# Will this change to a Trainium2 kernel pass its check?

The kernel runs 3 model parts in a row (ast, sdxl, stablelm) on the 8 cores of one Trainium2 chip. It is written with Tile and Bass and kept as a source tree under src/, which a build step joins into one file. The check builds it, runs it in the instruction-level simulator with the race detector on, and compares the outputs with a reference. The source before the change passes.

## The change

~~~diff
--- a/src/ast/layer.py
+++ b/src/ast/layer.py
@@ -26,6 +26,7 @@
     attention.first(env, cols)
 def publish(env):
     every = env.tile("y0.all")
-    env.exchange.gather([(every[:], env.tile("y0")[:])])
+    env.exchange.clear(every)
+    env.exchange.to_first([(every[:], env.tile("y0")[:])])
     env.nc.sync.dma_start(out=env.outs[0].rearrange("(r p) c -> p r c", r=CORES), in_=every[:])
 
--- a/src/common/exchange.py
+++ b/src/common/exchange.py
@@ -1,3 +1,5 @@
+from concourse import mybir
+from concourse.libnrt import CoreAddress, get_dma_mask_from_physical, logical_to_physical_core_id
 from src.common.shapes import CORES
 EVERYONE = [list(range(CORES))]
 class Exchange:
@@ -16,4 +18,24 @@
         self.send([[pair] for pair in pairs], "repeat", "R p f -> S p R f")
     def swap(self, waves):
         self.send(waves, "rearrange", "R p S f -> S p R f")
+    def clear(self, *targets):
+        for dst in targets:
+            self.env.nc.vector.memset(dst[:, 1:, :], 0.0)
+    def to_first(self, pairs):
+        tc, targets = self.env.tc, [dst for dst, _ in pairs]
+        for dst, src in pairs:
+            self.env.nc.vector.tensor_copy(dst[:, 0, :], src)
+        with tc.collective(replica_groups=EVERYONE, shared_outs=targets, sems=len(pairs), stream="first") as group:
+            for arm in tc.SwitchCoreId([mybir.EngineType.Pool]):
+                rank = arm.logical % CORES
+                chip = [logical_to_physical_core_id(arm.logical - rank + r, arm.node_id_4) for r in range(CORES)]
+                masks = [get_dma_mask_from_physical(core, chip[0]) for core in chip]
+                first = CoreAddress.from_physical(chip[0])
+                if not rank:
+                    group.wait_entry_barrier(synchronizes=[])
+                for arrived, (dst, src) in zip(group.sems, pairs):
+                    if rank:
+                        group.remote_dma(dst[:, rank, :], src, remote_sem=arrived, pid=first.pnc, routing_id=first.rid, dma_engine_mask=masks[rank])
+                    else:
+                        group.wait_inc(arrived, sum(mask.bit_count() for mask in masks[1:]), acquire=[dst])
 
--- a/src/sdxl/layer.py
+++ b/src/sdxl/layer.py
@@ -32,6 +32,7 @@
     env.nc.vector.tensor_copy(x[:, width:], before[:, : cfg.WIDTH - width])
 def publish(env):
     every = env.tile("y1.all")
-    env.exchange.gather([(every[:], env.tile("y1")[:, : cfg.WIDTH])])
+    env.exchange.clear(every)
+    env.exchange.to_first([(every[:], env.tile("y1")[:, : cfg.WIDTH])])
     env.nc.sync.dma_start(out=env.outs[1].rearrange("(r p) c -> p r c", r=CORES), in_=every[:])
 
--- a/src/stablelm/attention.py
+++ b/src/stablelm/attention.py
@@ -28,6 +28,7 @@
         work.run([lambda i=i: heads.scores(i) for i in range(cfg.HEADS)])
         heads.run()
 def send(env):
+    env.exchange.clear(*(env.tile(f"l.yall{b}") for b, _ in enumerate(ROWS)))
     env.exchange.gather([(env.tile(f"l.mall{j}")[:], env.tile(f"l.m{j}")[:]) for j in range(BLOCKS)])
 def out(env):
     weight, back, odd = env.tile("l.wo"), env.tile("l.back"), env.tile("l.odd")
@@ -46,7 +47,7 @@
                     y = env.tile(f"l.y{b}")
                     s.do("dve", env.nc.vector.tensor_copy, y[:size, :], out[b], needs=(made,))
 def end(env):
-    env.exchange.gather([(env.tile(f"l.yall{b}")[:size], env.tile(f"l.y{b}")[:size]) for b, (_, size) in enumerate(ROWS)])
+    env.exchange.to_first([(env.tile(f"l.yall{b}")[:size], env.tile(f"l.y{b}")[:size]) for b, (_, size) in enumerate(ROWS)])
     for b, (at, size) in enumerate(ROWS):
         every = env.tile(f"l.yall{b}")
         env.nc.sync.dma_start(out=env.outs[2][at : at + size, :].rearrange("p (r c) -> p r c", r=CORES), in_=every[:size])
--- a/src/stablelm/plan.py
+++ b/src/stablelm/plan.py
@@ -36,6 +36,6 @@
         *(Buffer(f"l.m{i}", [PART, cfg.TOKENS], BF16, "l.qkv", "l.out") for i in range(cfg.MINE // PART)),
         *(Buffer(f"l.mall{i}", [PART, CORES, cfg.TOKENS], BF16, "l.attn", "l.out") for i in range(cfg.MINE // PART)),
         *(Buffer(f"l.y{b}", [PART, cfg.MINE], BF16, "l.out", "l.end") for b, _ in enumerate(ROWS)),
-        *(Buffer(f"l.yall{b}", [PART, CORES, cfg.MINE], BF16, "l.out", "l.end") for b, _ in enumerate(ROWS)),
+        *(Buffer(f"l.yall{b}", [PART, CORES, cfg.MINE], BF16, "l.attn", "l.end") for b, _ in enumerate(ROWS)),
     ]
 
~~~

## Review

The change replaces a gather by a one-way send to the first core. The question for these lines is how src/common/exchange.py sends today: which semaphores, barriers and acquire lists the existing gather and swap paths use.

~~~text
$ cat -n src/common/exchange.py | sed -n '1,60p'
1	from src.common.shapes import CORES
2	EVERYONE = [list(range(CORES))]
3	class Exchange:
4	    def __init__(self, env):
5	        self.env = env
6	    def send(self, waves, kind, pattern):
7	        tc = self.env.tc
8	        targets = [dst for wave in waves for dst, _ in wave]
9	        with tc.collective(replica_groups=EVERYONE, shared_outs=targets, sems=len(waves)) as group:
10	            for arrived, wave in zip(group.sems, waves):
11	                count = 0
12	                for dst, src in wave:
13	                    count += group.remote_dma_broadcast_einops(dst, src, remote_sem=arrived, **{kind: pattern})
14	                group.wait_inc(arrived, count, acquire=[dst for dst, _ in wave])
15	    def gather(self, pairs):
16	        self.send([[pair] for pair in pairs], "repeat", "R p f -> S p R f")
17	    def swap(self, waves):
18	        self.send(waves, "rearrange", "R p S f -> S p R f")
~~~

The existing send opens one collective with default stream, sends by remote_dma_broadcast_einops and calls wait_inc on every core with an acquire list; no entry barrier call is visible there. The question is where lib/concourse defines collective, wait_entry_barrier, remote_dma, wait_inc and SwitchCoreId.

~~~text
$ grep -rnE 'def (collective|wait_entry_barrier|remote_dma|wait_inc|SwitchCoreId|remote_dma_broadcast_einops|get_dma_mask_from_physical|logical_to_physical_core_id|from_physical)\b|class .*Collective|class CoreAddress' lib/concourse
(library or docs, not printed)
~~~

The grep put TileCollectiveContext at lib/concourse/tile.py line 603, its wait_inc at 727, remote_dma at 1108, wait_entry_barrier at 1200 and collective at 2266. The question is what the class says about wait_inc and counts.

~~~text
$ cat -n lib/concourse/tile.py | sed -n '683,762p'
(library or docs, not printed)
~~~

By the docstring of wait_inc, the count announced on a slot need not be equal in all arms of a core switch; the join pads the lower arms up to the highest total, and a dependent placed behind the join is held to that total. The question for lines 2266 onward of lib/concourse/tile.py is what stream, sems and shared_outs mean there.

~~~text
$ cat -n lib/concourse/tile.py | sed -n '2266,2345p'
(library or docs, not printed)
~~~

By the docstring of _collective_alloc, a further stream over the same replica groups takes a further set of barrier semaphores (two sets with alternate_barrier_sems), while slots come from the context's ring; entry_for_body_only is left at its default. The question is what _collective_alloc asks for.

~~~text
$ cat -n lib/concourse/tile.py | sed -n '2345,2424p'
(library or docs, not printed)
~~~

_collective_alloc asks for alternate_barrier_sems where the transfers of the body leave some core of a replica group untied to another; the changed to_first passes a stream but no alternation. The question is in which order src/schedule.py runs the three layers and their publish, send and end.

~~~text
$ cat -n src/schedule.py | sed -n '1,60p'
1	STAGES = (
2	    ["setup", "a0.norm", "a.vectors", "s.vectors", "l.vectors", "a0.qkv", "a0.attn", "a0.out", "a0.mnorm", "a0.up", "a0.down", "s.columns", "a0.sum"]
3	    + ["a1.norm", "s.memory", "a1.qkv", "a1.attn", "a1.out", "a1.mnorm", "a1.up", "a1.down", "l.tables", "a1.sum"]
4	    + ["s.norm", "s.qkv", "s.attn", "s.out", "a.publish", "s.cross", "s.cout", "s.mnorm", "s.up", "s.down", "s.sum"]
5	    + ["l.norm", "s.publish", "l.qkv", "l.attn", "l.out", "l.end"]
6	)
7	FIRST, LAST = STAGES[0], STAGES[-1]
8	def run(env, work, loads):
9	    assert set(work) == set(STAGES), set(work) ^ set(STAGES)
10	    for stage in STAGES:
11	        before = env.stream.signals
12	        with env.nc.named_scope(stage):
13	            work[stage]()
14	            for name, make in loads:
15	                if env.arena.buffers[name].first == stage:
16	                    env.stream.load(name.replace(".", "_"), make(), env.stream.signals if env.stream.signals > before else 0)
~~~

The stage list puts a.publish before s.cross, s.publish before l.qkv, and l.end last, so stages of s and l lie between them. The hazards are: a barrier count reached by a later signal, slot counts, the moved l.yall bytes, unequal outputs. The question for lines 2424 onward of tile.py is how the ready signal is built and which arrivals and barrier counts it waits for.

~~~text
$ cat -n lib/concourse/tile.py | sed -n '2424,2503p'
(library or docs, not printed)
~~~

For the eight-core group of to_first, which passes no entry, the first ready signal is a high-priority Pool broadcast on the stream's barrier semaphore; it waits on wait_slots and releases the shared buffers. The question at lib/concourse/tile.py line 2623 is how SwitchCoreId treats its arms and the padding at the join.

~~~text
$ cat -n lib/concourse/tile.py | sed -n '2623,2702p'
(library or docs, not printed)
~~~

SwitchCoreId traces every arm it yields, and its join raises each lane and collective slot to the largest total, which closes the local padding question on the stated rule. The question for src/common/arena.py is how a buffer is placed, what tile kind it uses, and whether an earlier first stage for l.yall can move the bytes of other buffers.

~~~text
$ cat -n src/common/arena.py | sed -n '1,70p'
1	from src.common.shapes import F32
2	ALIGN = 64
3	class Buffer:
4	    def __init__(self, name, shape, dtype, first, last):
5	        self.name, self.shape, self.dtype = name, shape, dtype
6	        self.first, self.last = first, last
7	        size = 4 if dtype == F32 else 2
8	        for n in shape[1:]:
9	            size *= n
10	        self.bytes = -(-size // ALIGN) * ALIGN
11	        self.offset = None
12	def place(buffers, stages):
13	    number = {s: i for i, s in enumerate(stages)}
14	    spans = {b.name: (number[b.first], number[b.last]) for b in buffers}
15	    done, top = [], 0
16	    for b in sorted(buffers, key=lambda b: (spans[b.name][0] - spans[b.name][1], -b.bytes)):
17	        lo, hi = spans[b.name]
18	        busy = sorted((o.offset, o.offset + o.bytes) for o in done if spans[o.name][0] <= hi and lo <= spans[o.name][1])
19	        at = 0
20	        for start, end in busy:
21	            if at + b.bytes <= start:
22	                break
23	            at = max(at, end)
24	        b.offset = at
25	        done.append(b)
26	        top = max(top, at + b.bytes)
27	    return top
28	class Arena:
29	    def __init__(self, tc, stack, buffers, stages, limit):
30	        used = place(buffers, stages)
31	        assert used <= limit, f"SBUF plan takes {used} of {limit} bytes per partition"
32	        self.used, self.buffers, self.live = used, {b.name: b for b in buffers}, {}
33	        assert len(self.buffers) == len(buffers)
34	        self.by_tensor, self.turn = {}, dict.fromkeys(GROUPS, 0)
35	        self.pool = stack.enter_context(tc.sbuf_pool(name="arena", bufs=1))
36	        self.psum_pool = stack.enter_context(tc.psum_pool(name="banks", bufs=1))
37	    def known(self, tile):
38	        self.by_tensor[tile[:].tensor.name] = tile
39	        return tile
40	    def tile(self, name):
41	        if name not in self.live:
42	            b = self.buffers[name]
43	            self.live[name] = self.known(self.pool.tile(b.shape, b.dtype, name=name.replace(".", "_"), offset=b.offset))
44	        return self.live[name]
45	    def banks(self, first, shape, dtype=F32):
46	        return self.known(self.psum_pool.tile(shape, dtype, name=f"bank{first}", offset=first * BANK_BYTES))
47	    def psum(self, group, shape, dtype=F32):
48	        firsts = GROUPS[group]
49	        self.turn[group] += 1
50	        return self.banks(firsts[self.turn[group] % len(firsts)], shape, dtype)
51	BANK_BYTES = 2048
52	GROUPS = {"wide": (0, 2), "one": (4, 5, 6, 7)}
~~~

src/common/arena.py makes pool tiles at fixed offsets from stage spans, so l.yall moving to l.attn can shift later placements. The arena bytes stay open. The question for src/stablelm/attention.py is where the mall gather falls, and which rows of the tiles end reads.

~~~text
$ cat -n src/stablelm/attention.py | sed -n '1,56p'
1	from src.common.banks import Banks
2	from src.common.follow import FollowRounded
3	from src.common.gathered import Gathered
4	from src.common.section import Section
5	from src.common.shapes import CORES, HEAD, PART, SHARD
6	from src.stablelm import config as cfg
7	from src.stablelm.causal import Heads
8	from src.stablelm.plan import EARLIEST, MEETINGS, ROWS
9	from src.stablelm.project import BLOCKS, Projection
10	def follow(env, cols, before):
11	    columns, (x, y) = Gathered(env, "l", cfg.COLS, cfg.GATHER_WAVES), before
12	    gain, bias = (lambda k: cols.col("g_a", k)), (lambda k: cols.col("b_a", k))
13	    return FollowRounded(env, x, y, env.tile("l.n")[:], "work1", cfg.EPS, columns.mine, columns.size, gain, bias, slice(1, SHARD, 2))
14	def gather(env):
15	    Gathered(env, "l", cfg.COLS, cfg.GATHER_WAVES).send()
16	def share(env):
17	    y, width = env.tile("y1"), env.tile("s.x").shape[1]
18	    env.nc.vector.tensor_copy(y[:, width:], y[:, : cfg.WIDTH - width])
19	    env.exchange.swap([[(env.tile("l.back")[:], y[:].rearrange("p (s c) -> p s c", s=CORES))]])
20	def attend(env, cols):
21	    mixed = [env.tile(f"l.m{j}") for j in range(BLOCKS)]
22	    outs = [mixed[i // 2][i % 2 * HEAD : (i % 2 + 1) * HEAD, :] for i in range(cfg.HEADS)]
23	    with Section(env, "l_attention") as s:
24	        banks = Banks(env)
25	        s.warm(banks.flat(0), cfg.WARM)
26	        work = Projection(s, banks, cols, Gathered(env, "l", cfg.COLS, cfg.GATHER_WAVES))
27	        heads = Heads(s, banks, work.ready, outs)
28	        work.run([lambda i=i: heads.scores(i) for i in range(cfg.HEADS)])
29	        heads.run()
30	def send(env):
31	    env.exchange.gather([(env.tile(f"l.mall{j}")[:], env.tile(f"l.m{j}")[:]) for j in range(BLOCKS)])
32	def out(env):
33	    weight, back, odd = env.tile("l.wo"), env.tile("l.back"), env.tile("l.odd")
34	    with Section(env, "l_out") as s:
35	        banks = Banks(env)
36	        out = [banks.flat(b)[:size, : cfg.MINE] for b, (_, size) in enumerate(ROWS)]
37	        for b, (_, size) in enumerate(ROWS):
38	            starts = [(r, EARLIEST + start) for block, r, start in MEETINGS if block == b]
39	            s.accumulate(out[b], [(odd[:, start : start + size], back[:, r, :]) for r, start in starts], stop=False, mark=False)
40	        for j in range(BLOCKS):
41	            for b, (at, size) in enumerate(ROWS):
42	                last = j == BLOCKS - 1
43	                pairs = [(env.tile(f"l.mall{j}")[:, r, at : at + size], weight[:, 2 * r + j, :]) for r in range(CORES)]
44	                made = s.accumulate(out[b], pairs, start=False, stop=last, mark=last)
45	                if last:
46	                    y = env.tile(f"l.y{b}")
47	                    s.do("dve", env.nc.vector.tensor_copy, y[:size, :], out[b], needs=(made,))
48	def end(env):
49	    env.exchange.gather([(env.tile(f"l.yall{b}")[:size], env.tile(f"l.y{b}")[:size]) for b, (_, size) in enumerate(ROWS)])
50	    for b, (at, size) in enumerate(ROWS):
51	        every = env.tile(f"l.yall{b}")
52	        env.nc.sync.dma_start(out=env.outs[2][at : at + size, :].rearrange("p (r c) -> p r c", r=CORES), in_=every[:size])
53	assert PART == 2 * HEAD
~~~

The question for these lines is which exchanges tie all cores between a.publish, s.publish and l.end, as the stage tables show them.

~~~text
$ grep -rnE '"(s|l)\.[a-z]+": |MINE =|ROWS =|WIDTH =|TOKENS =|HEADS =|Shares\(|def (swap|gather|send|end|publish|enter)|BLOCKS =|SHARD =|y1|\bevery\b' src
src/sdxl/config.py:2:WIDTH = 1280
src/sdxl/config.py:3:NEXT_WIDTH = 2048
src/sdxl/config.py:8:MINE = (WHOLE + 1) * HEAD
src/sdxl/layer.py:14:        "s.vectors": lambda: cols.load(),
src/sdxl/layer.py:15:        "s.columns": lambda: cols.turn(),
src/sdxl/layer.py:16:        "s.memory": lambda: memory.make(env),
src/sdxl/layer.py:17:        "s.norm": lambda: (attention.gather(env), enter(env, env.tile("y0"))),
src/sdxl/layer.py:18:        "s.qkv": lambda: attention.attend(env),
src/sdxl/layer.py:19:        "s.attn": lambda: attention.send(env),
src/sdxl/layer.py:20:        "s.out": lambda: attention.out(env, cols),
src/sdxl/layer.py:21:        "s.cross": lambda: cross.attend(env),
src/sdxl/layer.py:22:        "s.cout": lambda: cross.out(env, cols),
src/sdxl/layer.py:23:        "s.mnorm": lambda: mlp.gather(env),
src/sdxl/layer.py:24:        "s.up": lambda: mlp.forward(env, cols),
src/sdxl/layer.py:25:        "s.down": lambda: mlp.send(env),
src/sdxl/layer.py:26:        "s.sum": lambda: mlp.add(env, next_norm()),
src/sdxl/layer.py:27:        "s.publish": lambda: publish(env),
src/sdxl/layer.py:29:def enter(env, before):
src/sdxl/layer.py:33:def publish(env):
src/sdxl/layer.py:34:    every = env.tile("y1.all")
src/sdxl/layer.py:35:    env.exchange.gather([(every[:], env.tile("y1")[:, : cfg.WIDTH])])
src/sdxl/layer.py:36:    env.nc.sync.dma_start(out=env.outs[1].rearrange("(r p) c -> p r c", r=CORES), in_=every[:])
src/sdxl/mlp.py:14:def gather(env):
src/sdxl/mlp.py:17:    source, shares = Gathered(env, "s.2", cfg.COLS, cfg.GATHER_WAVES), Shares(env, "s", WAVES)
src/sdxl/mlp.py:30:def send(env):
src/sdxl/mlp.py:31:    Shares(env, "s", WAVES).send()
src/sdxl/mlp.py:33:    Shares(env, "s", WAVES).add(env.tile("s.x")[:], env.tile("s.bdown")[:], follow, warm=(cfg.WARM_SUM, cfg.WARM_NORM))
src/sdxl/plan.py:55:        Buffer("y1", [SHARD, cfg.NEXT_WIDTH], BF16, "s.sum", "s.publish"),
src/sdxl/plan.py:56:        Buffer("y1.all", [SHARD, CORES, cfg.WIDTH], BF16, "l.norm", "l.attn"),
src/sdxl/attention.py:15:def gather(env):
src/sdxl/attention.py:42:def send(env):
src/common/shares.py:27:    def send(self):
src/common/gathered.py:19:        self.every = [env.tile(f"{tag}.h{i}") for i in range(waves)]
src/common/gathered.py:22:    def send(self):
src/common/gathered.py:24:        self.env.exchange.gather([(dst[:].rearrange(flat[0]), src[:].rearrange(flat[1])) for dst, src in zip(self.every, self.sent)])
src/common/gathered.py:28:        return self.every[k // self.size][:, cores, k % self.size, t]
src/common/exchange.py:6:    def send(self, waves, kind, pattern):
src/common/exchange.py:15:    def gather(self, pairs):
src/common/exchange.py:17:    def swap(self, waves):
src/common/shapes.py:4:TOKENS = 768
(76 lines in all)
~~~

src/stablelm/attention.py line 31 gathers l.m on all cores before l.end; mlp.gather at s.mnorm gathers s.2 on all cores before s.publish. Still open: whether outputs of the other seven cores count, and the Pool order chosen by the scheduler. The question is what the check reports.

## Verdict

1. The change replaces the gathers in a.publish, s.publish and l.end by one-way sends to the first core in stream "first". clear and tensor_copy fill the targets before the ready signal, which releases shared_outs (tile.py 2482-2491).
2. Before, every core waited for every peer. Now only rank 0 announces arrivals; the join raises the other arms' slots to the same total (tile.py 2645-2647), and the later dma_start waits for that total (757-760).
3. The weightiest order hazard is an early signal on the stream's barrier semaphore: tile.py 2363-2367 asks for alternation, and to_first passes none. Here mlp.gather in s.mnorm lies between the first two uses, and the send at stablelm/attention.py line 31 between the last two. Both tie all cores, and the later signal depends on their data. Pool likely issues the earlier barrier wait ahead of those sends; the scheduled order was not read, so this stays partly open.
4. l.yall now lives from l.attn. arena.py lines 18-24 keep overlapping spans apart, and line 31 asserts the limit; the total was not computed, but overflow is unlikely.
5. Seven cores now store their own share in slot 0 and zeros in slots 1 to 7. No line read shows whether these outputs are compared. This is the heaviest open risk; the first core's result is likely the one taken.

Forecast: passes.

## The check

~~~text
tile_stack_ast_sdxl_stablelm.py: 46 modules, 1806 lines
Relative error of output 0 in the simulator: 3.862e-03
Relative error of output 1 in the simulator: 4.693e-03
Relative error of output 2 in the simulator: 4.713e-03
1 passed
~~~

## What the pass rests on

The kernel passed with relative errors 3.862e-03, 4.693e-03 and 4.713e-03; the run did not show which order carried it. The question for the changed src/common/exchange.py is on which exact line the separate stream is named and where arrivals are acquired.

~~~text
$ cat -n src/common/exchange.py | sed -n '1,45p'
1	from concourse import mybir
2	from concourse.libnrt import CoreAddress, get_dma_mask_from_physical, logical_to_physical_core_id
3	from src.common.shapes import CORES
4	EVERYONE = [list(range(CORES))]
5	class Exchange:
6	    def __init__(self, env):
7	        self.env = env
8	    def send(self, waves, kind, pattern):
9	        tc = self.env.tc
10	        targets = [dst for wave in waves for dst, _ in wave]
11	        with tc.collective(replica_groups=EVERYONE, shared_outs=targets, sems=len(waves)) as group:
12	            for arrived, wave in zip(group.sems, waves):
13	                count = 0
14	                for dst, src in wave:
15	                    count += group.remote_dma_broadcast_einops(dst, src, remote_sem=arrived, **{kind: pattern})
16	                group.wait_inc(arrived, count, acquire=[dst for dst, _ in wave])
17	    def gather(self, pairs):
18	        self.send([[pair] for pair in pairs], "repeat", "R p f -> S p R f")
19	    def swap(self, waves):
20	        self.send(waves, "rearrange", "R p S f -> S p R f")
21	    def clear(self, *targets):
22	        for dst in targets:
23	            self.env.nc.vector.memset(dst[:, 1:, :], 0.0)
24	    def to_first(self, pairs):
25	        tc, targets = self.env.tc, [dst for dst, _ in pairs]
26	        for dst, src in pairs:
27	            self.env.nc.vector.tensor_copy(dst[:, 0, :], src)
28	        with tc.collective(replica_groups=EVERYONE, shared_outs=targets, sems=len(pairs), stream="first") as group:
29	            for arm in tc.SwitchCoreId([mybir.EngineType.Pool]):
30	                rank = arm.logical % CORES
31	                chip = [logical_to_physical_core_id(arm.logical - rank + r, arm.node_id_4) for r in range(CORES)]
32	                masks = [get_dma_mask_from_physical(core, chip[0]) for core in chip]
33	                first = CoreAddress.from_physical(chip[0])
34	                if not rank:
35	                    group.wait_entry_barrier(synchronizes=[])
36	                for arrived, (dst, src) in zip(group.sems, pairs):
37	                    if rank:
38	                        group.remote_dma(dst[:, rank, :], src, remote_sem=arrived, pid=first.pnc, routing_id=first.rid, dma_engine_mask=masks[rank])
39	                    else:
40	                        group.wait_inc(arrived, sum(mask.bit_count() for mask in masks[1:]), acquire=[dst])
~~~

Line 28 of the changed src/common/exchange.py names the stream, and line 40 acquires the arrivals on rank 0. Line 11 opens the default stream that other exchanges share. The question is whether the separate barrier semaphores of line 28 are what keeps a ready signal from arriving ahead of a peer's barrier wait.

The one-way body ties no sending core to another sending core. Stream "first" gives it its own barrier semaphores, and here its next signal depends on the data of at least one gather of the default stream that ties all cores. Without the stream argument, the next default collective signals the same barrier semaphore; a core that has only sent can signal while a peer still waits in the one-way entry. That wait can then be met by the later increment, and the race detector should likely report SemaphoreRace.

~~~diff
--- a/src/common/exchange.py
+++ b/src/common/exchange.py
@@ -25,7 +25,7 @@
         tc, targets = self.env.tc, [dst for dst, _ in pairs]
         for dst, src in pairs:
             self.env.nc.vector.tensor_copy(dst[:, 0, :], src)
-        with tc.collective(replica_groups=EVERYONE, shared_outs=targets, sems=len(pairs), stream="first") as group:
+        with tc.collective(replica_groups=EVERYONE, shared_outs=targets, sems=len(pairs)) as group:
             for arm in tc.SwitchCoreId([mybir.EngineType.Pool]):
                 rank = arm.logical % CORES
                 chip = [logical_to_physical_core_id(arm.logical - rank + r, arm.node_id_4) for r in range(CORES)]
~~~

The build likely succeeds and the simulator likely stops with SemaphoreRace on a barrier semaphore of the default stream, on Pool, at the first default collective that follows the one-way send of a.publish or s.publish.

~~~text
tile_stack_ast_sdxl_stablelm.py: 46 modules, 1806 lines
E   concourse.bass_interp.WorkerRaceCondition: Worker process crashed during simulation: 1 (exit code 1), 2 (exit code 1), 4 (exit code 1), 5 (exit code 1), 6 (exit code 1), 7 (exit code 1), 8 (exit code 1)
E   Worker 1 raised bass_rust.SemaphoreRace: Pool (I-8344) waits for semaphore $255 monotonic_255 >= 192, which can be met by core 0 (I-2541) (incremented it to 178), core 6 (I-2541) (incremented it to 180), core 4 (I-2541) (incremented it to 182), core 1 (I-2541) (incremented it to 184), core 3 (I-2541) (incremented it to 186), core 2 (I-2541) (incremented it to 188), core 5 (I-2541) (incremented it to 190), core 7 (I-2541) (incremented it to 192) and also by core 4 (I-2541) (incremented it to 182), core 1 (I-2541) (incremented it to 184), core 3 (I-2541) (incremented it to 186), core 2 (I-2541) (incremented it to 188), core 5 (I-2541) (incremented it to 190), core 7 (I-2541) (incremented it to 192), core 6 (I-3506) (incremented it to 194), core 5 (I-3506) (incremented it to 196): on hardware the wait may pass after either.
E   (The other workers' errors are in this exception's `raised`, and on stderr.)
1 failed
~~~

## Why

In src/common/exchange.py, to_first sends to the first core only, so its body does not tie the sending cores to each other. On the default stream, a core that has sent can signal the next exchange's barrier while a peer still waits at the one-way entry. The version with stream="first" passed. With that argument alone removed, the run raised SemaphoreRace: on core 0, Pool's wait for monotonic_255 >= 192 could be met by I-2541 increments alone or with I-3506 increments of cores 6 and 5 among them. The message does not name the exchanges, and the runs do not isolate what keeps successive uses of "first" apart.

Here the check passed with all-core exchanges alone on the default stream, and with one-way sends in a stream of their own; it failed when one-way sends shared the default stream.

Read before the verdict: src/common/exchange.py:1-60, lib/concourse/tile.py:683-762, lib/concourse/tile.py:2266-2345, lib/concourse/tile.py:2345-2424, src/schedule.py:1-60, lib/concourse/tile.py:2424-2503, lib/concourse/tile.py:2623-2702, src/common/arena.py:1-70, src/stablelm/attention.py:1-56.
